# Will this change to a Trainium2 kernel pass its check?

The kernel runs 3 model parts in a row (ditl, santa, persimmon) on the 8 cores of one Trainium2 chip. It is written with Tile and Bass and kept as a source tree under src/, which a build step joins into one file. The check builds it, runs it in the instruction-level simulator with the race detector on, and compares the outputs with a reference. The source before the change passes.

## The change

~~~diff
--- a/src/common/attention.py
+++ b/src/common/attention.py
@@ -32,24 +32,28 @@
     mark: str = ""
     after: object = None
     top_type: object = F32
-def maxima(env, cfg, banks, pool, u):
-    nc, n = env.nc, len(u.tiles)
-    top, parts = pool.tile([P, n], u.top_type, name="top", bufs=3), pool.tile([P, n, 2], F32, name="top_parts", bufs=3)
-    two = [t for t, j in enumerate(u.tiles) if cfg.seen(j) > BANK]
-    for t, j in enumerate(u.tiles):
+def maxima(env, cfg, banks, pool, pair):
+    nc, n, tiles = env.nc, len(pair[0].tiles), pair[0].tiles
+    tops = [pool.tile([P, n], u.top_type, name="top", bufs=4) for u in pair]
+    parts = [pool.tile([P, n, 2], F32, name="top_parts", bufs=4) for _ in pair]
+    two = [t for t, j in enumerate(tiles) if cfg.seen(j) > BANK]
+    for t, j in enumerate(tiles):
         seen = cfg.seen(j)
         for lo in range(0, seen, BANK):
             hi = min(seen, lo + BANK)
-            masked, ps = cfg.causal and hi == seen, banks.next([P, hi - lo])
-            nc.tensor.matmul(ps[:], lhsT=u.q1(t), rhs=u.k1(lo, hi), start=True, stop=not masked)
-            if masked:
-                nc.tensor.matmul(ps[:, hi - lo - P :], lhsT=env["ident"][:], rhs=env["mask_qk"][:], start=False, stop=True)
-            out = parts[:, t, lo // BANK : lo // BANK + 1] if t in two else top[:, t : t + 1]
-            nc.vector.tensor_reduce(out, ps[:], axis=mybir.AxisListType.X, op=ALU.max, negate=True)
+            masked, held = cfg.causal and hi == seen, [banks.next([P, hi - lo]) for _ in pair]
+            for u, ps in zip(pair, held):
+                nc.tensor.matmul(ps[:], lhsT=u.q1(t), rhs=u.k1(lo, hi), start=True, stop=not masked)
+                if masked:
+                    nc.tensor.matmul(ps[:, hi - lo - P :], lhsT=env["ident"][:], rhs=env["mask_qk"][:], start=False, stop=True)
+            for ps, top, part in zip(held, tops, parts):
+                out = part[:, t, lo // BANK : lo // BANK + 1] if t in two else top[:, t : t + 1]
+                nc.vector.tensor_reduce(out, ps[:], axis=mybir.AxisListType.X, op=ALU.max, negate=True)
             yield cost(1, hi - lo) + cost(masked, P)
-    if two:
-        nc.vector.tensor_tensor(top[:, two[0] :], parts[:, two[0] :, 0], parts[:, two[0] :, 1], ALU.min)
-    u.top = top
+    for u, top, part in zip(pair, tops, parts):
+        if two:
+            nc.vector.tensor_tensor(top[:, two[0] :], part[:, two[0] :, 0], part[:, two[0] :, 1], ALU.min)
+        u.top = top
 def weights(env, cfg, banks, out, u):
     nc, n = env.nc, len(u.tiles)
     last = u.tiles[-1] + 1 if cfg.causal else cfg.keys // P
@@ -77,16 +81,18 @@
     share = pool.tile([P, n], F32, name="share")
     nc.vector.reciprocal(share[:], ps[:, :, cfg.width])
     nc.vector.tensor_mul(u.out(), ps[:, :, : cfg.width], share[:].unsqueeze(2).to_broadcast([P, n, cfg.width]))
-def pipeline(env, cfg, roles, pool, slots, units, fillers):
+def pipeline(env, cfg, roles, pool, slots, units, fillers, side_by_side=1):
     n = len(units)
+    pieces = lambda u: [min(BANK, cfg.seen(j) - lo) for j in u.tiles for lo in range(0, cfg.seen(j), BANK)]
     pace = Pace(
-        first={i: [min(BANK, cfg.seen(j) - lo) for j in u.tiles for lo in range(0, cfg.seen(j), BANK)] for i, u in enumerate(units)},
+        first={i: [] if i % side_by_side else pieces(u) for i, u in enumerate(units)}, width=side_by_side,
         tiles={i: len(u.tiles) for i, u in enumerate(units)}, depth=len(slots.names), t=env.loom.t,
         second={i: [P * sum(not cfg.causal or j >= kt for j in u.tiles) for kt in range(cfg.seen(u.tiles[-1]) // P)] for i, u in enumerate(units)},
         n=n,
     )
     stages = {
-        "first": lambda u: maxima(env, cfg, roles["s1"], pool, u), "shift": lambda u: _shift(env, slots, u),
+        "first": lambda u: maxima(env, cfg, roles["s1"], pool, units[units.index(u) :][:side_by_side]),
+        "shift": lambda u: _shift(env, slots, u),
         "third": lambda u: blend(env, cfg, roles["pv"], pool, u.w, u), "second": lambda u: weights(env, cfg, roles["s2"], u.w, u),
     }
     streams, fillers = {}, list(fillers)
--- a/src/common/pace.py
+++ b/src/common/pace.py
@@ -2,7 +2,6 @@
 HOP = 0.06
 LOW = {"second": 1.1, "first": 1.0}
 DRY = 0.3
-LEAD = 1
 STAGES = ("shift", "second", "first", "third")
 def dve_max(columns):
     return 0.1 + columns / 960
@@ -11,6 +10,7 @@
 @dataclass
 class Pace:
     first: dict
+    width: int
     tiles: dict
     second: dict
     n: int
@@ -28,7 +28,7 @@
         if u >= self.n:
             return None
         needs = {
-            "first": lambda: self.slots["first"][0],
+            "first": lambda: self.slots["first"][self.width - 1],
             "shift": lambda: self.maxima.get(u),
             "second": lambda: None if u not in self.shifted or u - self.depth not in self.blended else max(self.shifted[u], self.slots["second"][0]),
             "third": lambda: self.weighted.get(u),
@@ -44,7 +44,7 @@
             if stage in (hungry if stage == "second" else now):
                 return stage, starts[stage]
         late = deadline[0] == "third" and self.at["second"][0] > deadline[1]
-        first = "first" in hungry and self.at["first"][0] <= self.at["second"][0] + LEAD
+        first = "first" in hungry and self.at["first"][0] <= self.at["second"][0] + self.width
         if filler and late and not (first and ahead["first"] < DRY):
             return "filler", self.pe
         if first:
@@ -60,11 +60,14 @@
         u, i = self.at[stage]
         before, self.pe = self.pe, start + us
         if stage == "first":
-            self.dve = max(self.dve, self.pe + HOP) + dve_max(self.first[u][i])
-            self.slots["first"] = self.slots["first"][1:] + [self.dve]
+            self.dve = max(self.dve, self.pe + HOP)
+            for _ in range(self.width):
+                self.dve += dve_max(self.first[u][i])
+                self.slots["first"] = self.slots["first"][1:] + [self.dve]
             last = i + 1 == len(self.first[u])
             if last:
-                self.maxima[u] = self.dve + HOP
+                for v in range(u, u + self.width):
+                    self.maxima[v] = self.dve + HOP
         elif stage == "shift":
             self.act = max(self.act, self.pe + HOP) + 0.47
             self.shifted[u], last = self.act + HOP, True
@@ -79,7 +82,7 @@
             if last:
                 self.dve = max(self.dve, self.pe + HOP) + 0.55
                 self.blended[u] = self.pe
-        self.at[stage] = (u + 1, 0) if last else (u, i + 1)
+        self.at[stage] = (u + (self.width if stage == "first" else 1), 0) if last else (u, i + 1)
         self.pe = before
         return last
 
--- a/src/ditl/attend.py
+++ b/src/ditl/attend.py
@@ -43,7 +43,7 @@
         attention.send_rows(env, rows[:, :n, :], f"d_mixed_{g.name}", n)
         yield 0.0
     return attention.Unit(
-        tiles=g.tiles, q1=lambda t: q()[:, g.first + t * P : g.first + (t + 1) * P], k1=lambda lo, hi: k()[:, lo:hi],
+        tiles=g.tiles, q1=lambda t: q()[ROWS[h], g.first + t * P : g.first + (t + 1) * P], k1=lambda lo, hi: k()[ROWS[h], lo:hi],
         q2=lambda lo, hi: q()[:, g.first + lo : g.first + hi], k2=lambda kt: k()[:, kt * P : (kt + 1) * P],
         v=lambda kt: v()[:, kt, h, :], out=lambda: rows[:, : len(g.tiles), HEAD * h : HEAD * h + HEAD],
         shift=shift, top_type=BF16,
@@ -57,5 +57,5 @@
         units += [_unit(env, roles, scratch, g, h, rows, shift) for h in range(HEADS)]
     q_b = queries_or_keys(env, roles["early"], GROUPS[1], 0, False)
     fillers = [(("shift", 0), q_b, ()), (("third", 0), values(env, roles["values"]), ())]
-    return attention.pipeline(env, ATTENTION, roles, pool, scratch["w"], units, fillers)
+    return attention.pipeline(env, ATTENTION, roles, pool, scratch["w"], units, fillers, side_by_side=HEADS)
 
--- a/src/ditl/first.py
+++ b/src/ditl/first.py
@@ -33,6 +33,7 @@
                 env.nc.vector.tensor_scalar(rows, env[f"d_x{before}"][:], moments[:, 0:1], rstd[:], ALU.subtract, ALU.mult)
                 ps = rows_to_columns(env, banks, rows, P, K)
                 env.nc.scalar.copy(env["d_h1"][:, :, before * P : (before + 1) * P], ps[:])
+                env.loom.warm(0.4)
             last = now
             yield
 def own_columns(env, banks):
~~~

## Review

The diff makes maxima work on a pair of units, with two score tiles per step held at once, and limits q1 and k1 to ROWS[h]. It passes side_by_side=HEADS and uses ROWS[h] in src/ditl/attend.py. What are ROWS and the shift in that file?

~~~text
$ cat -n src/ditl/attend.py | sed -n '1,65p'
1	from src.common import attention, exchange
2	from src.common.env import ACT, ALU, BF16
3	from src.common.geometry import P
4	from src.common.linear import accumulate, cost, features_by_tokens
5	from src.ditl.config import ATTENTION, GROUPS, HEAD, HEADS, K, TILES, TOKENS
6	ROWS = (slice(0, HEAD), slice(HEAD, 2 * HEAD))
7	OTHERS = (slice(HEAD, P), slice(0, HEAD))
8	SHIFT = (slice(HEAD, HEAD + 1), slice(0, 1))
9	def begin(env):
10	    nc = env.nc
11	    for name in ("d_q0", "d_q1", "d_k0", "d_k1", "d_v"):
12	        env.take(name)
13	    for h in range(HEADS):
14	        nc.gpsimd.memset(env[f"d_q{h}"][OTHERS[h], :], 0)
15	        one = env["ident"][OTHERS[h], SHIFT[h]]
16	        nc.scalar.copy(env[f"d_k{h}"][OTHERS[h], :], one.to_broadcast([HEAD, TOKENS]))
17	    nc.gpsimd.memset(env["d_v"][:, :, :, HEAD : HEAD + 1], 1.0)
18	def value_bias(env):
19	    env.nc.scalar.activation(env.take("d_v_bias")[:], env["ident"][:], ACT.Copy, scale=env["d_bias"][:, 2:3])
20	def queries_or_keys(env, banks, g, m, both=True):
21	    nc, cols = env.nc, slice(g.first, g.first + g.cols)
22	    def evacuate(_, ps):
23	        for i in range(HEADS):
24	            out, rows, bias = env[f"d_{'qk'[m]}{i}"][ROWS[i], cols], ps[ROWS[i], :], env["d_bias"][ROWS[i], m : m + 1]
25	            if i and both:
26	                nc.vector.tensor_scalar(out, rows, bias, None, ALU.add)
27	            else:
28	                nc.scalar.activation(out, rows, ACT.Identity, bias=bias)
29	    return features_by_tokens(env, banks, lambda k, m: env["d_w_qkv"][:, k, m, :], K, (m,), lambda k: env["d_h1"][:, k, cols], g.cols, evacuate)
30	def values(env, banks):
31	    for j in range(TILES):
32	        h, w, ps = env["d_h1"], env["d_w_qkv"], ps if j % 4 else banks.next([P, 4, P])
33	        pairs = [(h[:, k, j * P : (j + 1) * P], w[:, k, 2, :]) for k in range(K)]
34	        accumulate(env, ps[:, j % 4, :], [*pairs, (env["ones"][:], env["d_v_bias"][:])])
35	        if j % 4 == 3:
36	            env.nc.scalar.copy(env["d_v"][:, j - 3 : j + 1, :, :HEAD], ps[:].rearrange("p t (h e) -> p t h e", h=HEADS))
37	        yield cost(K, P)
38	def _unit(env, roles, scratch, g, h, rows, shift):
39	    q, k, v, mark = lambda: env[f"d_q{h}"], lambda: env[f"d_k{h}"], lambda: env["d_v"], f"d.attn.{g.name}"
40	    cols = slice(g.first, g.first + g.cols)
41	    def after():
42	        n = len(g.tiles)
43	        attention.send_rows(env, rows[:, :n, :], f"d_mixed_{g.name}", n)
44	        yield 0.0
45	    return attention.Unit(
46	        tiles=g.tiles, q1=lambda t: q()[:, g.first + t * P : g.first + (t + 1) * P], k1=lambda lo, hi: k()[:, lo:hi],
47	        q2=lambda lo, hi: q()[:, g.first + lo : g.first + hi], k2=lambda kt: k()[:, kt * P : (kt + 1) * P],
48	        v=lambda kt: v()[:, kt, h, :], out=lambda: rows[:, : len(g.tiles), HEAD * h : HEAD * h + HEAD],
49	        shift=shift, top_type=BF16,
50	        row=lambda: q()[SHIFT[h], cols],
51	        mark=mark if h == HEADS - 1 else "", after=after if h == HEADS - 1 else None,
52	    )
53	def attend(env, roles, pool, scratch):
54	    shift, units = attention.row_shift(env, roles["s2"]), []
55	    for g in GROUPS:
56	        rows = scratch["mrow"].next()
57	        units += [_unit(env, roles, scratch, g, h, rows, shift) for h in range(HEADS)]
58	    q_b = queries_or_keys(env, roles["early"], GROUPS[1], 0, False)
59	    fillers = [(("shift", 0), q_b, ()), (("third", 0), values(env, roles["values"]), ())]
60	    return attention.pipeline(env, ATTENTION, roles, pool, scratch["w"], units, fillers)
~~~

The lines showed that q_b and values are fillers due at ("shift", 0) and ("third", 0), and that the old q1 and k1 read every row. Hazards named: (a) the wider lead may start "first" of the second pair before q_b writes its columns; (b) banks in role s1 for two held tiles; (c) row-sliced matmuls overlapping; (d) warm in first.py. How does Pace order stages?

~~~text
$ cat -n src/common/pace.py | sed -n '1,80p'
1	from dataclasses import dataclass, field
2	HOP = 0.06
3	LOW = {"second": 1.1, "first": 1.0}
4	DRY = 0.3
5	LEAD = 1
6	STAGES = ("shift", "second", "first", "third")
7	def dve_max(columns):
8	    return 0.1 + columns / 960
9	def act_exp(columns):
10	    return 0.12 + columns / 1300
11	@dataclass
12	class Pace:
13	    first: dict
14	    tiles: dict
15	    second: dict
16	    n: int
17	    depth: int
18	    t: dict
19	    slots: dict = field(default_factory=lambda: {"first": [0.0] * 3, "second": [0.0] * 3})
20	    def __post_init__(self):
21	        self.at = dict.fromkeys(("first", "second", "third", "shift"), (0, 0))
22	        self.maxima, self.shifted, self.weighted, self.blended = {}, {}, {}, dict.fromkeys(range(-self.depth, 0), 0.0)
23	    pe = property(lambda self: self.t["pe"], lambda self, at: self.t.__setitem__("pe", at))
24	    dve = property(lambda self: self.t["dve"], lambda self, at: self.t.__setitem__("dve", at))
25	    act = property(lambda self: self.t["act"], lambda self, at: self.t.__setitem__("act", at))
26	    def ready(self, stage):
27	        u, i = self.at[stage]
28	        if u >= self.n:
29	            return None
30	        needs = {
31	            "first": lambda: self.slots["first"][0],
32	            "shift": lambda: self.maxima.get(u),
33	            "second": lambda: None if u not in self.shifted or u - self.depth not in self.blended else max(self.shifted[u], self.slots["second"][0]),
34	            "third": lambda: self.weighted.get(u),
35	        }[stage]()
36	        return None if needs is None else max(self.pe, needs)
37	    def choose(self, filler, deadline=("", 0)):
38	        starts = {s: at for s in STAGES if (at := self.ready(s)) is not None}
39	        held = deadline[0] if self.at.get(deadline[0]) == (deadline[1], 0) else ""
40	        now = [s for s in starts if starts[s] <= self.pe + 0.05 and s != held]
41	        ahead = {"second": self.act - self.pe, "first": self.dve - self.pe}
42	        hungry = [s for s in now if s in LOW and ahead[s] < LOW[s]]
43	        for stage in ("shift", "second", "third"):
44	            if stage in (hungry if stage == "second" else now):
45	                return stage, starts[stage]
46	        late = deadline[0] == "third" and self.at["second"][0] > deadline[1]
47	        first = "first" in hungry and self.at["first"][0] <= self.at["second"][0] + LEAD
48	        if filler and late and not (first and ahead["first"] < DRY):
49	            return "filler", self.pe
50	        if first:
51	            return "first", starts["first"]
52	        if filler or not starts:
53	            return "filler", self.pe
54	        for stage, engine in (("second", self.act), ("first", self.dve)):
55	            if stage in starts:
56	                starts[stage] = max(starts[stage], engine - LOW[stage])
57	        stage = min(starts, key=starts.get)
58	        return stage, starts[stage]
59	    def take(self, stage, us, start):
60	        u, i = self.at[stage]
61	        before, self.pe = self.pe, start + us
62	        if stage == "first":
63	            self.dve = max(self.dve, self.pe + HOP) + dve_max(self.first[u][i])
64	            self.slots["first"] = self.slots["first"][1:] + [self.dve]
65	            last = i + 1 == len(self.first[u])
66	            if last:
67	                self.maxima[u] = self.dve + HOP
68	        elif stage == "shift":
69	            self.act = max(self.act, self.pe + HOP) + 0.47
70	            self.shifted[u], last = self.act + HOP, True
71	        elif stage == "second":
72	            self.act = max(self.act, self.pe + HOP) + act_exp(self.second[u][i])
73	            self.slots["second"] = self.slots["second"][1:] + [self.act]
74	            last = i + 1 == len(self.second[u])
75	            if last:
76	                self.weighted[u] = self.act + HOP
77	        else:
78	            last = i + 1 == self.tiles[u]
79	            if last:
80	                self.dve = max(self.dve, self.pe + HOP) + 0.55
~~~

The lines of attend.py did not show who calls warm. Hazard (d) is that warm, added inside the loop of src/ditl/first.py, may write a PSUM bank or take engine time others rely on. What do that loop and its neighbours do?

~~~text
$ cat -n src/ditl/first.py | sed -n '1,80p'
1	from src.common import norm
2	from src.common.env import ACT, ALU, F32
3	from src.common.flip import rows_to_columns
4	from src.common.geometry import CORES, OWN, P
5	from src.ditl.config import EPS, GROUPS, K, MINE, WIDTH
6	ON_ACT = (1,)
7	def pick(env):
8	    nc = env.nc
9	    pid = nc.gpsimd.partition_id()
10	    mine = env["ident"][:].rearrange("p (r i) -> p r i", r=CORES)[:, pid, :]
11	    nc.gpsimd.tensor_copy(env.take("d_pick")[:], mine)
12	def _moments(env, pool, j, xn):
13	    nc, x = env.nc, env[f"d_x{j}"]
14	    out, rstd = pool.tile([P, 2], F32, name="x_moments", bufs=3), pool.tile([P, 1], F32, name="x_rstd", bufs=3)
15	    if j in ON_ACT:
16	        norm.row_moments_by_act(env, pool, out[:], x[:], WIDTH, xn)
17	    else:
18	        norm.row_moments(env, pool, out[:], x[:], WIDTH)
19	    nc.scalar.activation(rstd[:], out[:, 1:2], ACT.Ln, bias=env["d_eps"][:])
20	    nc.scalar.activation(rstd[:], rstd[:], ACT.Exp, scale=-0.5)
21	    return out, rstd
22	def columns(env, banks, pool):
23	    env.nc.vector.memset(env.take("d_eps")[:], EPS)
24	    last = None
25	    for g in (*GROUPS, None):
26	        for t, j in enumerate(g.tiles if g else (None,)):
27	            if g and t == 0:
28	                env.take(f"d_xn_{g.name}")
29	            xn = env[f"d_xn_{g.name}"][:, t, :] if g else None
30	            now = (j, xn, *_moments(env, pool, j, xn)) if g else None
31	            if last:
32	                before, rows, moments, rstd = last
33	                env.nc.vector.tensor_scalar(rows, env[f"d_x{before}"][:], moments[:, 0:1], rstd[:], ALU.subtract, ALU.mult)
34	                ps = rows_to_columns(env, banks, rows, P, K)
35	                env.nc.scalar.copy(env["d_h1"][:, :, before * P : (before + 1) * P], ps[:])
36	            last = now
37	            yield
38	def own_columns(env, banks):
39	    pick, held = env["d_pick"], []
40	    for k in range(0, K, 4):
41	        ps = banks[k // 4].next([P, 4, MINE])
42	        for c in range(k, k + 4):
43	            for g in GROUPS:
44	                for j in g.tiles:
45	                    rows = env[f"d_x{j}"][:, c * P : (c + 1) * P]
46	                    env.nc.tensor.matmul(ps[:, c - k, j * OWN : (j + 1) * OWN], lhsT=rows, rhs=pick[:], start=True, stop=True)
47	        held.append(ps)
48	        yield
49	    xf = env.take("d_xf")
50	    for i, ps in enumerate(held):
51	        env.nc.scalar.copy(xf[:, 4 * i : 4 * i + 4, :], ps[:])
52	    yield
~~~

The lines read so far did not show the definition of warm nor its users. Where is warm defined and used over the whole of src/, and where are pipeline, maxima and diagonal_shift called, so that the other users of the changed functions are listed?

~~~text
$ grep -rnE 'warm|pipeline\(|maxima\(|diagonal_shift\(|row_shift\(|LEAD' src
src/ditl/attend.py:54:    shift, units = attention.row_shift(env, roles["s2"]), []
src/ditl/attend.py:60:    return attention.pipeline(env, ATTENTION, roles, pool, scratch["w"], units, fillers)
src/schedule.py:4:from src.common.warm import warmer
src/schedule.py:44:    env.loom = Loom(env.nc, warmer(env, program.roles["warm"]))
src/common/pace.py:5:LEAD = 1
src/common/pace.py:47:        first = "first" in hungry and self.at["first"][0] <= self.at["second"][0] + LEAD
src/common/warm.py:3:def warmer(env, banks):
src/common/warm.py:4:    def warm(us):
src/common/warm.py:8:    return warm
src/common/loom.py:27:    def __init__(self, nc, warm):
src/common/loom.py:28:        self.nc, self.warm, self.tasks, self.reached = nc, warm, [], {}
src/common/loom.py:99:            self.warm(idle - WARM_FROM / 2)
src/common/loom.py:118:            self.warm(us - WARM_FROM / 2)
src/common/attention.py:35:def maxima(env, cfg, banks, pool, u):
src/common/attention.py:80:def pipeline(env, cfg, roles, pool, slots, units, fillers):
src/common/attention.py:89:        "first": lambda u: maxima(env, cfg, roles["s1"], pool, u), "shift": lambda u: _shift(env, slots, u),
src/common/attention.py:141:def diagonal_shift(env, banks, slots):
src/common/attention.py:151:def row_shift(env, banks):
src/santa/run.py:104:    p.env.loom.warm(3)
src/santa/attend.py:31:    shift = attention.diagonal_shift(env, roles["s2_s"], scratch["diag"])
src/santa/attend.py:35:    yield from attention.pipeline(env, ATTENTION, roles, pool, scratch["w"], units, fillers)
src/program.py:16:            "late": (4, 6, 7), "warm": (5,), "values": (6, 7), "early": (5,), "write": (6, 7),
~~~

The grep showed warm defined in src/common/warm.py, role warm on bank 5 like role early, and LEAD only in pace.py. The test of pace.py 47 admits "first" up to a unit index of second plus LEAD, which the change replaces by the width, so with width 2 it admits unit 2 early. The lines read so far did not show the banks behind role s1, which must hold two score tiles at once (hazard b). Where do the roles s1, s2, pv, early and values stand in src/?

~~~text
$ grep -rnE 's1|"pv"|"early"|"s2"|mrow|Banks|roles' src
src/ditl/plan.py:66:    ("d_yrows1", (48, 1024), BF16, "s.up.a", "s.up.a", 44544),
src/ditl/plan.py:70:    ("d_mrow0", (P, 3, 128), BF16, "start", "d.attn.b", 119296),
src/ditl/plan.py:71:    ("d_mrow1", (P, 3, 128), BF16, "start", "d.attn.b", 120064),
src/ditl/run.py:19:    env, work = p.env, p.roles["work"]
src/ditl/run.py:33:    env, work, wide, pool = p.env, p.roles["work"], p.roles["wide"], p.pool
src/ditl/run.py:36:    p.columns_of_x, p.own_x = d_first.columns(env, wide, pool), d_first.own_columns(env, (p.roles["pv"], p.roles["chain"]))
src/ditl/run.py:48:    env, work, wide, pool, columns = p.env, p.roles["work"], p.roles["wide"], p.pool, p.d_columns
src/ditl/run.py:68:    env.loom.later("d.attn", d_attend.attend(env, p.roles, pool, p.scratch["d"]))
src/ditl/run.py:74:    env, loom, roles, columns = p.env, p.env.loom, p.roles, p.d_columns
src/ditl/run.py:77:        modulation.bias_through(env, roles["chain"], env["d_bias"][:, 3:7], lambda k, m: w_up[:, k, m * P : (m + 1) * P], 4, 3, up_bias)()
src/ditl/run.py:79:        work = d_out.chain(env, roles[banks], p.pool, columns, p.d[name], bias)
src/ditl/run.py:85:        p.p_columns.flip(env, roles["spare"])
src/ditl/run.py:86:        loom.later("fold.bias", fold.input_bias(env, roles["spare"], p.s_columns))
src/ditl/run.py:87:        loom.later("d.up.a", d_mlp.up(env, roles["wide"], p.plain, p.d["a"]), after=("d.h.a", 8))
src/ditl/run.py:93:        loom.later("d.down.a", d_mlp.down(env, roles["wide"], p.d["a"]), after=("d.up.a", 0))
src/ditl/run.py:96:    env, loom, wide = p.env, p.env.loom, p.roles["wide"]
src/ditl/attend.py:38:def _unit(env, roles, scratch, g, h, rows, shift):
src/ditl/attend.py:53:def attend(env, roles, pool, scratch):
src/ditl/attend.py:54:    shift, units = attention.row_shift(env, roles["s2"]), []
src/ditl/attend.py:56:        rows = scratch["mrow"].next()
src/ditl/attend.py:57:        units += [_unit(env, roles, scratch, g, h, rows, shift) for h in range(HEADS)]
src/ditl/attend.py:58:    q_b = queries_or_keys(env, roles["early"], GROUPS[1], 0, False)
src/ditl/attend.py:59:    fillers = [(("shift", 0), q_b, ()), (("third", 0), values(env, roles["values"]), ())]
src/ditl/attend.py:60:    return attention.pipeline(env, ATTENTION, roles, pool, scratch["w"], units, fillers)
src/schedule.py:44:    env.loom = Loom(env.nc, warmer(env, program.roles["warm"]))
src/common/arena.py:51:class Banks:
src/common/attention.py:80:def pipeline(env, cfg, roles, pool, slots, units, fillers):
src/common/attention.py:89:        "first": lambda u: maxima(env, cfg, roles["s1"], pool, u), "shift": lambda u: _shift(env, slots, u),
src/common/attention.py:90:        "third": lambda u: blend(env, cfg, roles["pv"], pool, u.w, u), "second": lambda u: weights(env, cfg, roles["s2"], u.w, u),
src/santa/plan.py:40:    ("s_yrows1", (16, 2048), BF16, "p.attn", "end", 157344),
src/santa/plan.py:44:    ("s_mrow0", (P, 3, 256), BF16, "d.fin.b", "s.up.a", 66304),
src/santa/plan.py:45:    ("s_mrow1", (P, 3, 256), BF16, "d.fin.b", "s.up.a", 67840),
src/santa/run.py:17:    env, pool, s, banks = p.env, p.pool, p.s[name], p.roles["chain" if name == "a" else "spare"]
src/santa/run.py:27:    env, loom, roles = p.env, p.env.loom, p.roles
src/santa/run.py:33:        loom.later("s.q.a", project.queries(env, roles["wide"], p.s["a"]), after=("s.h1.a", 8))
src/santa/run.py:41:    loom.later("s.attn", s_attend.attend(env, roles, p.pool, p.scratch["s"], load_rest), after=("s.kv.a", 8))
src/santa/run.py:42:    loom.chain("d.fin.c", d_mlp.finish(env, roles["chain"], p.pool, p.d["c"]), after=("d.down.c", 9), eager=False)
src/santa/run.py:45:    env, loom, roles = p.env, p.env.loom, p.roles
src/santa/run.py:47:        p.flips = chain.from_iterable(p_attend.flip_keys(env, roles["work"], c) for c in range(SEQS // CHUNK))
src/santa/run.py:50:        loom.chain("s.out.b", s_out.chain(env, roles["out_b"], p.pool, p.s_columns, p.s["b"]), after=("s.attn.b", 6))
(63 lines in all)
~~~

The first grep showed line 16 of src/program.py giving banks to late, warm, values and early, but not s1, s2 and pv. What are the full role table and the pool, since the pair holds two tiles of role s1 at once?

~~~text
$ cat -n src/program.py | sed -n '1,75p'
1	from src.common.arena import Banks, Slots
2	from src.common.columns import Columns
3	from src.common.line import Line, Plain
4	from src.ditl.config import COLUMNS as D_COLUMNS
5	from src.ditl.config import GROUPS as D_GROUPS
6	from src.persimmon.config import COLUMNS as P_COLUMNS
7	from src.santa.config import COLUMNS as S_COLUMNS
8	from src.santa.config import DOWN_ORDER
9	from src.santa.config import GROUPS as S_GROUPS
10	class Program:
11	    def __init__(self, env, stack):
12	        self.env, arena = env, env.arena
13	        self.pool = stack.enter_context(env.tc.tile_pool(name="small", bufs=1))
14	        banks = {
15	            "s1": (0, 1, 2), "s2": (3, 4, 5), "work": (4, 5), "pv": (6,), "wide": (0, 1, 2), "chain": (7,),
16	            "late": (4, 6, 7), "warm": (5,), "values": (6, 7), "early": (5,), "write": (6, 7),
17	            "spare": (3,), "four": (4,), "six": (6,), "s1_s": (0, 1), "s2_s": (4, 5), "two": (2,), "out_a": (7, 3), "out_b": (4, 6),
18	        }
19	        self.roles = {name: Banks(arena, firsts, name) for name, firsts in banks.items()}
20	        self.scratch = {
21	            tag: {
22	                "w": Slots(arena, weights), "diag": Slots(arena, (f"{tag}_diag0", f"{tag}_diag1")),
23	                "mrow": Slots(arena, (f"{tag}_mrow0", f"{tag}_mrow1")),
24	            }
25	            for tag, weights in (("d", ("d_w0", "d_w1", "d_w2")), ("s", ("s_w0", "s_w1")))
26	        }
27	        self.d_columns, self.s_columns, self.p_columns = (
28	            Columns(table, f"{tag}_rows", f"{tag}_cols") for table, tag in ((D_COLUMNS, "d"), (S_COLUMNS, "s"), (P_COLUMNS, "p"))
29	        )
30	        self.line, self.plain = Line(env, "line"), Plain(env)
31	        self.d, self.s = {g.name: g for g in D_GROUPS}, {g.name: g for g in S_GROUPS}
32	        self.unfinished, self.writes = list(DOWN_ORDER), [((3, 4, 5), 3, 3), ((0,), 0, 1), ((1,), 1, 1), ((2,), 2, 1)]
~~~

The grep placed the calls that start columns and attend in src/ditl/run.py at lines 36 and 68. What else is queued around them, at what point do begin and the first queries and keys run, and with which banks?

~~~text
$ cat -n src/ditl/run.py | sed -n '14,80p'
14	from src.persimmon.config import EARLY
15	from src.santa import fold
16	from src.santa import load as s_load
17	from src.traffic import GROUPS as EXCHANGES
18	def load_first(p):
19	    env, work = p.env, p.roles["work"]
20	    env.stream, env.traffic = Stream(env), Traffic(env, EXCHANGES)
21	    env.take("d_h1")
22	    d_load.rows(env, range(4), env.nc.scalar)
23	    consts.load(env)
24	    d_load.condition(env)
25	    d_load.modulation(env)
26	    d_load.mod_bias(env)
27	    d_load.rows(env, range(4, 8))
28	    d_load.input_weights(env)
29	    p.d_columns.load(env)
30	    d_attend.begin(env)
31	    d_first.pick(env)
32	def first_norm(p):
33	    env, work, wide, pool = p.env, p.roles["work"], p.roles["wide"], p.pool
34	    modulation.condition(env, work, pool)
35	    env.nc.scalar.preload_act_table_set(EXP_AND_LN)
36	    p.columns_of_x, p.own_x = d_first.columns(env, wide, pool), d_first.own_columns(env, (p.roles["pv"], p.roles["chain"]))
37	    for j in range(8):
38	        next(p.columns_of_x)
39	        if j == 3:
40	            modulation.product(env, work)
41	            send = modulation.send(env, work, pool)
42	        if j == 4:
43	            send()
44	        if j > 5:
45	            next(p.own_x)
46	    p.d_columns.flip(env, work)
47	def modulate(p):
48	    env, work, wide, pool, columns = p.env, p.roles["work"], p.roles["wide"], p.pool, p.d_columns
49	    a, b, c = D_GROUPS
50	    modulation.spread(env, work)
51	    d_load.weights(env)
52	    s_load.input_weights(env)
53	    bias, w = env.take("d_bias"), env["d_w_qkv"]
54	    first = columns.at["ditl_b_q"][0]
55	    add = modulation.bias_through(env, work, bias[:, 0:3], lambda k, m: w[:, k, m, :], 3, 0, env["d_cols"][:, first : first + 3])
56	    next(p.columns_of_x)
57	    add()
58	    modulation.scale_rows(env, lambda k: w[:, k, :, :].rearrange("p m c -> p (m c)"))
59	    for g, m in ((a, 1), (b, 1), (a, 0), (c, 1), (c, 0)):
60	        for _ in d_attend.queries_or_keys(env, work, g, m, m == 1):
61	            pass
62	    d_attend.value_bias(env)
63	    next(p.own_x)
64	    modulation.add_gated_bias(env, pool, env["d_xf"][:], P, 2, columns.of(env, "ditl_b_o"), env.nc.gpsimd)
65	    consts.load_masks(env, env.nc.gpsimd)
66	    for cols in (p.s_columns, p.p_columns):
67	        cols.load(env, env.nc.gpsimd)
68	    env.loom.later("d.attn", d_attend.attend(env, p.roles, pool, p.scratch["d"]))
69	def attention(p, name):
70	    if name == "a":
71	        s_load.output_weight(p.env, 0)
72	    p.env.loom.until("d.attn.a" if name == "a" else "d.attn")
73	def output(p, name):
74	    env, loom, roles, columns = p.env, p.env.loom, p.roles, p.d_columns
75	    def up_bias():
76	        up_bias, w_up = columns.of(env, "ditl_b_up"), env["d_w_up"]
77	        modulation.bias_through(env, roles["chain"], env["d_bias"][:, 3:7], lambda k, m: w_up[:, k, m * P : (m + 1) * P], 4, 3, up_bias)()
78	    def chain_of(name, banks, bias=None):
79	        work = d_out.chain(env, roles[banks], p.pool, columns, p.d[name], bias)
80	        loom.chain(f"d.out.{name}", work, after=(f"d.attn.{name}", 7))
~~~

The filler hazard (a) needs the size of GROUPS, HEAD, K and the ATTENTION shape. How are they defined, and where are cost and features_by_tokens defined in src/?

~~~text
$ grep -rnE '^(GROUPS|HEAD|HEADS|K|TOKENS|TILES|ATTENTION|WIDTH)\b|Group\(|def cost|def features_by_tokens|class Group' src
src/ditl/config.py:3:WIDTH = 1024
src/ditl/config.py:4:K = WIDTH // 128
src/ditl/config.py:5:TOKENS = 1024
src/ditl/config.py:6:TILES = TOKENS // 128
src/ditl/config.py:10:HEADS = 2
src/ditl/config.py:11:HEAD = 64
src/ditl/config.py:13:GROUPS = (Group((0, 1, 2), "a"), Group((3, 4, 5), "b"), Group((6, 7), "c"))
src/ditl/config.py:14:ATTENTION = Shape(width=HEAD, scale=0.125, causal=False, keys=TOKENS)
src/traffic.py:1:GROUPS = (
src/common/geometry.py:6:class Group:
src/common/linear.py:6:def cost(matmuls, columns):
src/common/linear.py:23:def features_by_tokens(env, banks, weight, k_tiles, m_tiles, act, cols, evacuate):
src/santa/config.py:3:WIDTH = 2048
src/santa/config.py:4:K = WIDTH // 128
src/santa/config.py:6:TOKENS = 768
src/santa/config.py:7:TILES = TOKENS // 128
src/santa/config.py:11:HEADS = 2
src/santa/config.py:12:HEAD = 128
src/santa/config.py:14:GROUPS = (Group((0, 1, 2), "a"), Group((3, 4, 5), "b"))
src/santa/config.py:16:ATTENTION = Shape(width=HEAD, scale=0.088388348, causal=True, keys=TOKENS)
src/persimmon/config.py:1:WIDTH = 2048
src/persimmon/config.py:2:K = WIDTH // 128
src/persimmon/config.py:4:HEADS = 4
~~~

ATTENTION is not causal with 1024 keys, so no mask matmul runs in the DiT pair. Warm takes bank 5 (role warm), which role work (4, 5) also uses. run.py calls send() at lines 41-43 and add() at lines 55-57 across calls to columns, which now warms: hazard (e), a live work tile in bank 5. Where in src/ditl are the work tiles of modulation allocated?

~~~text
$ grep -rnE 'def modulation|def bias_through|def product|def send|def condition|def spread|\.next\(\[' src
src/ditl/first.py:41:        ps = banks[k // 4].next([P, 4, MINE])
src/ditl/mlp.py:13:        ps, bias = banks.next([P, g.cols]), env["d_bias"]
src/ditl/attend.py:32:        h, w, ps = env["d_h1"], env["d_w_qkv"], ps if j % 4 else banks.next([P, 4, P])
src/ditl/load.py:8:def condition(env):
src/ditl/load.py:13:def modulation(env):
src/ditl/modulation.py:9:def condition(env, banks, pool):
src/ditl/modulation.py:18:    ps = banks.next([P, 8], BF16)
src/ditl/modulation.py:21:def product(env, banks):
src/ditl/modulation.py:22:    silu, acc = env["d_silu"], banks.next([P, 6])
src/ditl/modulation.py:27:def send(env, banks, pool):
src/ditl/modulation.py:30:    ps = banks.next([6, P])
src/ditl/modulation.py:36:def spread(env, banks):
src/ditl/modulation.py:38:    ps = banks.next([P, 48])
src/ditl/modulation.py:44:def bias_through(env, banks, out, weight, m_tiles, s, biases):
src/ditl/modulation.py:46:    ps = banks.next([P, m_tiles])
src/common/flip.py:4:    ps = banks.next([P, blocks, n], BF16)
src/common/flip.py:9:    ps = banks.next([n, blocks * P], BF16)
src/common/norm.py:22:    ps = banks.next([P, n])
src/common/line.py:8:    def product(self, ps, n, pair, columns, reads, writes, engine, evacuate, arrivals=None):
src/common/line.py:25:    def product(self, ps, n, pair, columns, reads, writes, engine, evacuate, arrivals=None):
src/common/warm.py:5:        ps = banks.next([P, P])
src/common/columns.py:17:        ps = banks.next([P, self.rows], BF16)
src/common/linear.py:25:        ps = banks.next([P, cols])
src/common/linear.py:29:    ps = banks.next([P, m_tiles, n])
src/common/linear.py:37:    ps, recv = banks.next([P, n]), env[name][:].rearrange("p r k t -> p r (k t)")
src/common/attention.py:43:            masked, ps = cfg.causal and hi == seen, banks.next([P, hi - lo])
src/common/attention.py:59:        ps = banks.next([P, cols])
src/common/attention.py:70:    ps = banks.next([P, len(u.tiles), cfg.width + 1])
src/common/attention.py:128:def send_rows(env, rows, name, n):
src/common/attention.py:133:        held.append(banks.next([P, 8, n], BF16))
src/common/attention.py:154:        ps = banks.next([1, n * P])
src/common/exchange.py:23:    def send(self, name, view, src, sizes, **form):
src/santa/mlp.py:13:        ps, bias = banks.next([P, g.cols]), env["s_cols"]
src/santa/mlp.py:23:        ps = banks.next([P, 4, P])
src/santa/project.py:8:def spread(env, banks, pool, g):
src/santa/project.py:21:    ps = banks.next([g.own, 2, P])
src/santa/project.py:31:    ps = banks.next([P, n, P], BF16)
src/santa/fold.py:11:    first, ps = columns.at[name][0], banks.next([P, m_tiles])
src/santa/out.py:13:        ps = banks.next([P, 8, g.own])
src/persimmon/rows.py:25:        ps = banks.next([SEQS, (hi - lo) * OWN])
(48 lines in all)
~~~

The grep placed cost at line 6 and features_by_tokens at line 23 of src/common/linear.py. For hazard (a) and for bank 5 under role early, how many pieces does q_b have and where does it allocate its tile?

~~~text
$ cat -n src/common/linear.py | sed -n '1,50p'
1	from src.common import exchange
2	from src.common.geometry import CORES, P
3	COLUMN = 1 / 1950
4	LEAST = 0.026
5	GRAIN = 0.5
6	def cost(matmuls, columns):
7	    return matmuls * max(LEAST, columns * COLUMN + 0.002)
8	def accumulate(env, ps, pairs):
9	    for _ in accumulating(env, ps, len(pairs), lambda i: pairs[i], 0):
10	        pass
11	def accumulating(env, ps, n, pair, columns, arrivals=None):
12	    traced = 0.0
13	    for i in range(n):
14	        lhsT, rhs = pair(i)
15	        product = env.nc.tensor.matmul(ps, lhsT=lhsT, rhs=rhs, start=i == 0, stop=i == n - 1)
16	        if arrivals:
17	            exchange.read(env, arrivals, product)
18	        traced += cost(1, columns)
19	        if traced >= GRAIN and i < n - 1:
20	            yield traced
21	            traced = 0.0
22	    yield traced
23	def features_by_tokens(env, banks, weight, k_tiles, m_tiles, act, cols, evacuate):
24	    for m in m_tiles:
25	        ps = banks.next([P, cols])
26	        yield from accumulating(env, ps[:], k_tiles, lambda k: (weight(k, m), act(k)), cols)
27	        evacuate(m, ps)
28	def few_tokens(env, banks, weight, k_tiles, m_tiles, act, n, arrivals=None):
29	    ps = banks.next([P, m_tiles, n])
30	    for m in range(m_tiles):
31	        for k in range(k_tiles):
32	            product = env.nc.tensor.matmul(ps[:, m, :], lhsT=weight(k, m), rhs=act(k), start=k == 0, stop=k == k_tiles - 1)
33	            if arrivals:
34	                exchange.read(env, arrivals, product)
35	    return ps
36	def add_blocks(env, banks, name, n):
37	    ps, recv = banks.next([P, n]), env[name][:].rearrange("p r k t -> p r (k t)")
38	    for r in range(CORES):
39	        product = env.nc.tensor.matmul(ps[:], lhsT=env["ident"][:], rhs=recv[:, r, :], start=r == 0, stop=r == CORES - 1)
40	        exchange.read(env, name, product)
41	    return ps
~~~

In role work, condition takes bank 4, product at line 22 bank 5, send at line 30 bank 4. Which of these stay live across the added warm calls?

~~~text
$ cat -n src/ditl/modulation.py | sed -n '1,75p'
1	from src.common import exchange
2	from src.common.env import ACT, ALU, BF16, F32
3	from src.common.geometry import P
4	from src.ditl.config import K
5	def section(env, s):
6	    return env["d_mod"][:].rearrange("p r m -> p (r m)")[:, 8 * s : 8 * s + K]
7	def section_bf16(env, s, k):
8	    return env["d_mod_bf"][:, 8 * s + k : 8 * s + k + 1]
9	def condition(env, banks, pool):
10	    nc = env.nc
11	    cond, silu = env["d_cond"], env.take("d_silu")
12	    half = pool.tile([8, P], F32, name="half_tanh")
13	    nc.scalar.activation(half[:], cond[:], ACT.Tanh, scale=0.5)
14	    rows = pool.tile([8, P], F32, name="silu_rows")
15	    nc.vector.scalar_tensor_tensor(rows[:], half[:], 1.0, cond[:], ALU.add, ALU.mult)
16	    halved = pool.tile([8, P], BF16, name="silu_half")
17	    nc.vector.tensor_scalar(halved[:], rows[:], 0.5, None, ALU.mult)
18	    ps = banks.next([P, 8], BF16)
19	    nc.tensor.transpose(ps[:], halved[:], env["ident"][:8, :8])
20	    nc.vector.tensor_copy(silu[:], ps[:])
21	def product(env, banks):
22	    silu, acc = env["d_silu"], banks.next([P, 6])
23	    for m in range(6):
24	        for k in range(K):
25	            env.nc.tensor.matmul(acc[:, m : m + 1], lhsT=env["d_w_mod"][:, k, m * P : (m + 1) * P], rhs=silu[:, k : k + 1], start=k == 0, stop=k == K - 1)
26	    env.live["d_mod_acc"] = acc
27	def send(env, banks, pool):
28	    nc, own, cols = env.nc, env.take("d_mod_own"), pool.tile([P, 6], F32, name="mod_cols")
29	    nc.scalar.copy(cols[:], env.live["d_mod_acc"][:])
30	    ps = banks.next([6, P])
31	    nc.tensor.transpose(ps[:], cols[:], env["ident_f32"][:])
32	    def add():
33	        nc.vector.tensor_add(own[:], ps[:], env["d_b_mod"][:])
34	        exchange.gather(env, "d_mod_rows", own[:], "R m p -> S (R m) p")
35	    return add
36	def spread(env, banks):
37	    nc, gain, mod = env.nc, env.take("d_gain"), env.take("d_mod")
38	    ps = banks.next([P, 48])
39	    nc.tensor.transpose(ps[:], env["d_mod_rows"][:], env["ident_f32"][:48, :48])
40	    env.stream.wait_for(nc.vector.tensor_copy(mod[:].rearrange("p r m -> p (r m)"), ps[:]).ins.name)
41	    nc.vector.tensor_copy(env.take("d_mod_bf")[:], ps[:])
42	    for i, s in enumerate((1, 4)):
43	        nc.vector.tensor_scalar(gain[:, 8 * i : 8 * i + 8], section(env, s), 1.0, None, ALU.add)
44	def bias_through(env, banks, out, weight, m_tiles, s, biases):
45	    nc = env.nc
46	    ps = banks.next([P, m_tiles])
47	    for m in range(m_tiles):
48	        for k in range(K):
49	            nc.tensor.matmul(ps[:, m : m + 1], lhsT=weight(k, m), rhs=section_bf16(env, s, k), start=k == 0, stop=k == K - 1)
50	    return lambda: nc.vector.tensor_add(out, ps[:], biases)
51	def scale_rows(env, weight):
52	    for k in range(K):
53	        env.nc.vector.tensor_scalar(weight(k), weight(k), env["d_gain"][:, k : k + 1], None, ALU.mult)
54	def add_gated_bias(env, pool, x, n, s, biases, engine=None):
55	    engine = engine or env.nc.vector
56	    t = pool.tile([P, K], F32, name="gated_bias")
57	    engine.tensor_mul(t[:], section(env, s), biases)
58	    return engine.tensor_add(x, x, t[:].unsqueeze(2).to_broadcast([P, K, n])).ins.name
59	def add_gated(env, out, x, ps, n, s, rounded=None):
60	    nc = env.nc
61	    t = env.take("d_gated")[:, :, :n]
62	    nc.vector.tensor_mul(t, ps, section(env, s).unsqueeze(2).to_broadcast([P, K, n]))
63	    if rounded is not None:
64	        nc.vector.tensor_add(rounded, t, x)
65	    nc.vector.tensor_add(out, t, x)
~~~

The role table gives work banks 4 and 5 in turn, and the grep showed a tile per call at line 17 of src/common/columns.py. How many work tiles does d_columns.flip take, which fixes the banks of spread and bias_through?

~~~text
$ cat -n src/common/columns.py | sed -n '1,30p'
1	from src.common.env import BF16, F32
2	from src.common.geometry import P
3	class Columns:
4	    def __init__(self, table, rows_region, cols_region):
5	        self.at, n = {}, 0
6	        for name, rows in table:
7	            self.at[name] = (n, rows)
8	            n += rows
9	        assert n <= P
10	        self.rows, self.rows_region, self.cols_region = n, rows_region, cols_region
11	    def load(self, env, engine=None):
12	        tile = env.take(self.rows_region)
13	        for name, (at, rows) in self.at.items():
14	            source = env.ins[name].rearrange("(n p) -> n p", p=P)
15	            (engine or env.nc.sync).dma_start(out=tile[at : at + rows, :], in_=source)
16	    def flip(self, env, banks):
17	        ps = banks.next([P, self.rows], BF16)
18	        env.nc.tensor.transpose(ps[:], env[self.rows_region][: self.rows, :], env["ident"][: self.rows, : self.rows])
19	        env.nc.vector.tensor_copy(env.take(self.cols_region)[:, : self.rows], ps[:])
20	    def of(self, env, name, k=None):
21	        at, rows = self.at[name]
22	        tile = env[self.cols_region]
23	        return tile[:, at : at + rows] if k is None else tile[:, at + k : at + k + 1]
~~~

Turns of role work: condition 0, product 1, send 2, flip 3, spread 4, bias_through 5, so bias_through sits in bank 5 and its add() reads it after the ninth columns step, which warms bank 5 (hazard e). Hazard (e) is weighed with each engine in trace order. The question is whether a wait closes a cycle.

## Verdict

1. The change takes maxima for two heads together, reads 64 rows per head, widens the lead and adds warm matmuls in columns.
2. Row slices: begin zeroes the other rows of q (attend.py 14), so scores are unchanged. Role s1 has banks 0, 1, 2 and a pair takes two different ones.
3. Lead: unit 2 may now start before shift 0, while q_b writes group b. A first step makes slots[1] wait 0.06 + 0.1 + 512/960 = 0.69 us, so pace.py 52-53 return the filler. q_b has 8 matmuls in pieces of 3, 3 and 2; pair a has 3 tiles times 2 pieces, 6 steps. q_b likely ends first.
4. Tops: four buffers hold two pairs; the test of pace.py 47 admits pair c once second reaches unit 2, after shifts 0 and 1, but lines 54-58 can choose first without that test.
5. Weightiest: warm uses bank 5. Work turns put product (1) there, read by send's copy before the next warm, and bias_through (5), read by add() after the ninth columns step. If warm waits for add(), add() needs only the bias matmuls and earlier DVE work, all traced before warm, so even in engine order PE stalls without a cycle.
6. Open: small-pool growth against free SBUF was not measured, likely small. The kernel likely passes.

Forecast: passes.

## The check

~~~text
tile_stack_ditl_santa_persimmon.py: 45 modules, 2186 lines
Relative error of output 0 in the simulator: 2.257e-03
Relative error of output 1 in the simulator: 4.509e-03
Relative error of output 2 in the simulator: 5.118e-03
1 passed
~~~

## What the pass rests on

The check passed, which agrees with the forecast but does not show why. A pair of three query tiles keeps two top_parts tiles open through six steps, so their buffer count matters. Where do top_parts and ORDERED stand in src/, and which engines does ORDERED name?

~~~text
$ grep -rnE 'ORDERED|top_parts|part\[|name="top"' src
src/schedule.py:13:ORDERED = {getattr(mybir.EngineType, name) for name in ("PE", "Activation", "DVE", "Pool", "SP")}
src/schedule.py:45:    with env.tc.manual_schedule(engines=ORDERED):
src/common/attention.py:37:    tops = [pool.tile([P, n], u.top_type, name="top", bufs=4) for u in pair]
src/common/attention.py:38:    parts = [pool.tile([P, n, 2], F32, name="top_parts", bufs=4) for _ in pair]
src/common/attention.py:50:                out = part[:, t, lo // BANK : lo // BANK + 1] if t in two else top[:, t : t + 1]
src/common/attention.py:55:            nc.vector.tensor_tensor(top[:, two[0] :], part[:, two[0] :, 0], part[:, two[0] :, 1], ALU.min)
src/persimmon/rows.py:53:        nc.vector.tensor_mul(part[:], x, y)
~~~

The grep showed all five engine names PE, Activation, DVE, Pool and SP in ORDERED at line 13 of src/schedule.py, and top_parts at line 38 of src/common/attention.py with four buffers. Do the two parts of a pair need separate buffers for the build to order the DVE?

The bufs=4 of top_parts gives the two heads of a pair a slot each while their partial maxima alternate on DVE. With one slot, the first reduce of the second head should wait until the first head's part has had its last use, the tensor_tensor of line 55. That instruction is traced after the waiting reduce, and both are on DVE, one of the engines in ORDERED, which line 45 of src/schedule.py gives to tc.manual_schedule. If DVE keeps that order, the two wait for each other, and the build should stop in Tile's scheduler.

~~~diff
--- a/src/common/attention.py
+++ b/src/common/attention.py
@@ -35,7 +35,7 @@
 def maxima(env, cfg, banks, pool, pair):
     nc, n, tiles = env.nc, len(pair[0].tiles), pair[0].tiles
     tops = [pool.tile([P, n], u.top_type, name="top", bufs=4) for u in pair]
-    parts = [pool.tile([P, n, 2], F32, name="top_parts", bufs=4) for _ in pair]
+    parts = [pool.tile([P, n, 2], F32, name="top_parts", bufs=1) for _ in pair]
     two = [t for t, j in enumerate(tiles) if cfg.seen(j) > BANK]
     for t, j in enumerate(tiles):
         seen = cfg.seen(j)
~~~

Deadlock at the build is likely: Tile's scheduler should report an instruction waiting for the top_parts slot, near the reduce at line 51 of src/common/attention.py, and the simulated run should not start.

~~~text
tile_stack_ditl_santa_persimmon.py: 45 modules, 2186 lines
E   concourse.bass_interp.DeadlockException: Deadlock detected!
E   Tile top_parts_715 (needed by I-721, InstTensorReduce from src/common/attention.py:51) is waiting for a slot of tag 'top_parts' (without tag= or offset=, a tile's tag is its name) of pool 'small' (bufs=1); all of that tag's slots are held by top_parts_714.
E   Tile s1_755 (needed by I-757, InstMatmult from src/common/attention.py:46) is waiting for a slot of tag 'offset=2048 bytes=2048 bufs=1 align_bytes=32' of pool 'banks' (bufs=1); all of that tag's slots are held by s1_717.
E   If the tiles on a line above must be live at the same time, raise bufs= for their tag or give some of them another tag.
E   If tiles on the same bytes must be live at the same time, give one of them other bytes, for example with offset= or a larger ring window.
Core 0 deadlocked waiting for tile slot top_parts_715 (space=SB, bytes=4096, tag=Some("top_parts_small_101")) in I-721
Core 0 deadlocked waiting for tile slot s1_755 (space=PSUM, bytes=262144, tag=Some("offset=2048 bytes=2048 bufs=1 align_bytes=32_banks_98")) in I-757
(cores stuck: [0]; every core's waits and its program are in check.log)
1 failed
~~~

## Why

In src/common/attention.py, maxima keeps two top_parts tiles open for a pair: their reduces alternate on DVE at line 51, and each tile is read by a tensor_tensor of line 55, traced after all the pair's reduces. With bufs=4 the check passed. With bufs=1 as the one edit, Tile's scheduler stopped at the build: top_parts_715, needed by a reduce at line 51, waited for the slot held by top_parts_714, whose tensor_tensor is traced after that reduce, also on DVE. This shows one slot to be too few here, not that four are needed. The runs do not isolate the wider lead, the warm matmuls on bank 5 or the four top buffers. In these sources, three top_parts slots passed for one open tile and four passed for two held, while one slot for two failed.

Read before the verdict: src/ditl/attend.py:1-65, src/common/pace.py:1-80, src/ditl/first.py:1-80, src/program.py:1-75, src/ditl/run.py:14-80, src/common/linear.py:1-50, src/ditl/modulation.py:1-75, src/common/columns.py:1-30.
